# Will this change to a Trainium2 kernel pass its check?

The kernel runs 3 model parts in a row (whispe, codegen350, persimmon) on the 8 cores of one Trainium2 chip. It is written with Tile and Bass and kept as a source tree under src/, which a build step joins into one file. The check builds it, runs it in the instruction-level simulator with the race detector on, and compares the outputs with a reference. The source before the change passes.

## The change

~~~diff
--- a/src/common/finish.py
+++ b/src/common/finish.py
@@ -19,11 +19,12 @@
 def copy_rows(k, out, pair, rows):
     k.nc.vector.tensor_copy(out=out[rows, :WIDE], in_=pair[0][rows, 0, :])
     k.nc.scalar.copy(out=out[rows, WIDE:], in_=pair[1][rows, 0, :])
-def store(k, box, out, first, tiles, after=None):
+def store(k, box, out, first, tiles, after=None, last=False):
     view = out.rearrange("(j r t) c -> j t r c", r=8, t=SLICE)
     for i in range(tiles):
         rows = box[:, i * SLICE : (i + 1) * SLICE, :].rearrange("r t c -> t r c")
-        dma = k.nc.sync.dma_start(out=view[first + i], in_=rows, max_dma_last_dim=ROW)
+        queue = (k.nc.sync, k.nc.scalar)[i % 2 if last else 0]
+        dma = queue.dma_start(out=view[first + i], in_=rows, max_dma_last_dim=ROW)
         if after is not None:
             behind(k, dma, after, "keeps the queues free for an exchange")
 
--- a/src/common/norms.py
+++ b/src/common/norms.py
@@ -32,14 +32,20 @@
         self.mv = k.small.tile([PARTS, 1, 2], F32, name="ln_mv")
         moments_dve(k, self.halves, self.mv[rows, 0, :], rows)
         self.rstd = inverse_deviation(k, self.mv, rows)
-    def write(self, z):
+    def write(self, z, shared=True):
         k, rows, mean, rstd = self.k, self.rows, self.mv[self.rows, 0, 0:1], self.rstd[self.rows, :]
-        shift = k.small.tile([PARTS, 1], F32, name="ln_shift")
-        k.nc.vector.scalar_tensor_tensor(out=shift[rows, :], in0=mean, scalar=-1.0, in1=rstd, op0=ALU.mult, op1=ALU.mult)
-        k.nc.vector.tensor_scalar(
-            out=z[rows, :CHUNK], in0=self.halves[0], scalar1=mean, scalar2=rstd, op0=ALU.subtract, op1=ALU.mult
-        )
-        k.nc.scalar.activation(out=z[rows, CHUNK:], in_=self.halves[1], func=ACT.Identity, bias=shift[rows, :], scale=rstd)
+        if shared:
+            shift = k.small.tile([PARTS, 1], F32, name="ln_shift")
+            k.nc.vector.scalar_tensor_tensor(out=shift[rows, :], in0=mean, scalar=-1.0, in1=rstd, op0=ALU.mult, op1=ALU.mult)
+        for n in range(1 if shared else 2):
+            at = slice(CHUNK * n, CHUNK * (n + 1))
+            k.nc.vector.tensor_scalar(
+                out=z[rows, at], in0=self.halves[n], scalar1=mean, scalar2=rstd, op0=ALU.subtract, op1=ALU.mult
+            )
+        if shared:
+            k.nc.scalar.activation(
+                out=z[rows, CHUNK:], in_=self.halves[1], func=ACT.Identity, bias=shift[rows, :], scale=rstd
+            )
 def gain_bias(k, out, turned, gain, bias, engine):
     if engine == "act":
         k.nc.scalar.activation(out=out, in_=turned, func=ACT.Identity, bias=bias, scale=gain)
--- a/src/persimmon/finish.py
+++ b/src/persimmon/finish.py
@@ -11,5 +11,5 @@
     reduce_rows(k, pair, parts, ROWS, "p.bdn", (k["c.y"],), cols.start)
     copy_rows(k, y[:, cols], pair, ROWS)
     collect(k, k[f"e.p{half}"], y[ROWS, cols])
-    store(k, k[f"e.p{half}"], k.outs[2][:, cols], 0, TILES)
+    store(k, k[f"e.p{half}"], k.outs[2][:, cols], 0, TILES, last=half == 1)
 
--- a/src/persimmon/norm_in.py
+++ b/src/persimmon/norm_in.py
@@ -13,6 +13,7 @@
 def norm(k):
     RowNorm(k, k[f"c.total{ROWS.start}"], ROWS).write(k.take("p.z"))
 def send(k, bank):
-    own, to = k.take("p.zl"), hidden(k, "e.h1", 32)
-    turn_rows(k, "p_turn", bank, own, k["p.z"], ROWS, lambda half: k.exchange.gather_blocks(to, own[:], half))
+    own, to, flat = k.take("p.zl"), hidden(k, "e.h1", 32), "p r b c -> p r (b c)"
+    turn_rows(k, "p_turn", bank, own, k["p.z"], ROWS)
+    k.exchange.gather(to.rearrange(flat), own[:].rearrange("p b c -> p (b c)"))
 
--- a/src/schedule.py
+++ b/src/schedule.py
@@ -67,6 +67,7 @@
     p_norm.widen(k)
     w_out.prepare(k)
     fold = p_fold.Fold(k, 6)
+    warm(k, 5, 12)
     fold.step(4)
     w_out.project(k, w.LEAD, 2)
     fold.step(10)
@@ -76,10 +77,13 @@
     w_out.project(k, w.TRAIL, 0)
     fold.step(10)
     w_out.measure(k, w.TRAIL)
-    w_up.start(k, w.LEAD, "e.h0", 2, 2).run()
+    lead = w_up.start(k, w.LEAD, "e.h0", 2, 2)
+    lead.step(16)
+    lead.store()
+    w_out.send(k, w.TRAIL, 0, "e.h1", "w.hl1", shared=False)
+    lead.run()
+    w_out.keep(k, w.TRAIL)
     k.take("p.scaled")
-    w_out.send(k, w.TRAIL, 2, "e.h1", "w.hl1")
-    w_out.keep(k, w.TRAIL)
     k.stream.run_behind(p_plan.DOWN_LOADS[:2], k["w.arrived0"])
     w_down.run(k, LEAD, (0, 2, 4, 0))
     for j in LEAD:
--- a/src/whispe/out_proj.py
+++ b/src/whispe/out_proj.py
@@ -23,8 +23,8 @@
             nc.tensor.matmul(out, lhsT=mixg[:, r, :], rhs=wo[:, r, cols], start=False, stop=r == 7)
 def measure(k, rows):
     k.live[f"w.norm{rows.start}"] = RowNorm(k, k[f"w.sum{rows.start}"], rows)
-def send(k, rows, bank, landing, hl):
-    k[f"w.norm{rows.start}"].write(k["w.z"])
+def send(k, rows, bank, landing, hl, shared=True):
+    k[f"w.norm{rows.start}"].write(k["w.z"], shared)
     own, to = k.take(hl), hidden(k, landing, rows.stop - rows.start)
     turn_rows(k, "w_turn2", bank, own, k["w.z"], rows, lambda half: k.exchange.gather_blocks(to, own[:], half))
 def keep(k, rows):
~~~

## Review

The diff reorders the second whispe send before the end of the lead up projection, adds a warm, changes a gather and a store queue. This read of src/schedule.py asks what stands before these lines.

~~~text
$ cat -n src/schedule.py | sed -n '1,80p'
1	from src.codegen350 import attend as c_attend
2	from src.codegen350 import config as c
3	from src.codegen350 import down as c_down
4	from src.codegen350 import ffn_up as c_up
5	from src.codegen350 import hand_over as c_hand
6	from src.codegen350 import norm_in as c_norm
7	from src.codegen350 import plan as c_plan
8	from src.codegen350 import qkv as c_qkv
9	from src.codegen350 import rotary as c_rotary
10	from src.common import landing
11	from src.common.norms import EXP_SET
12	from src.common.transpose import warm
13	from src.persimmon import down as p_down
14	from src.persimmon import ffn_up as p_up
15	from src.persimmon import finish as p_finish
16	from src.persimmon import fold as p_fold
17	from src.persimmon import norm_in as p_norm
18	from src.persimmon import plan as p_plan
19	from src.whispe import attend as w_attend
20	from src.whispe import config as w
21	from src.whispe import ffn_down as w_down
22	from src.whispe import ffn_up as w_up
23	from src.whispe import hand_over as w_hand
24	from src.whispe import norm_in as w_norm
25	from src.whispe import out_proj as w_out
26	from src.whispe import plan as w_plan
27	from src.whispe import qkv as w_qkv
28	STAGES = (
29	    "start", "w.norm", "w.qkv", "w.attend", "w.out", "w.up", "w.down", "w.hand", "c.norm", "w.late", "c.qkv", 
30	    "c.attend", "c.up", "c.down", "w.last", "c.hand", "p.norm", "c.late", "p.up", "p.down", "p.finish", "end",
31	)
32	LEAD, TRAIL = range(4), range(4, 6)
33	C_LEAD, C_TRAIL = range(2, 4), range(2)
34	def shards():
35	    return {**w_plan.SHARDS, **c_plan.SHARDS, **p_plan.SHARDS}
36	def buffers(tables):
37	    weights = [*w_plan.WEIGHTS, *c_plan.WEIGHTS, *p_plan.WEIGHTS]
38	    return [*tables, *landing.BUFFERS, *weights, *w_plan.WORK, *c_plan.WORK, *p_plan.WORK]
39	def load(k):
40	    group = []
41	    w_norm.load(k)
42	    for one in (w_qkv.load, w_out.load, w_hand.load, c_norm.load, c_hand.load, p_finish.load):
43	        one(k, group)
44	    k.nc.scalar.preload_act_table_set(EXP_SET)
45	    k.stream.run(w_plan.LOADS[:3])
46	    k.stream.small(k.nc.sync, group)
47	    k.stream.run(w_plan.LOADS[3:] + c_plan.LOADS)
48	    for one in (w_up.load, c_up.load, p_up.load):
49	        one(k)
50	    w_attend.prepare(k)
51	    k.take_rows("w.xl", w.MINE)
52	    k.consts.late()
53	def fold_weights(k, blocks):
54	    for fb in blocks:
55	        p_fold.weights(k, fb)
56	def nothing():
57	    pass
58	def run(k):
59	    w_norm.run(k, w_qkv.Projections(k).step)
60	    k.stream.run(p_plan.UP_LOADS)
61	    k.local_rows(k["w.xl"], k.ins["whispe_x"], w.TILES)
62	    c_rotary.load(k)
63	    p_norm.load(k)
64	    w_attend.run(k)
65	    k.consts.selectors()
66	    c_rotary.tables(k)
67	    p_norm.widen(k)
68	    w_out.prepare(k)
69	    fold = p_fold.Fold(k, 6)
70	    fold.step(4)
71	    w_out.project(k, w.LEAD, 2)
72	    fold.step(10)
73	    w_out.measure(k, w.LEAD)
74	    w_out.send(k, w.LEAD, 4, "e.h0", "w.hl0")
75	    w_out.keep(k, w.LEAD)
76	    w_out.project(k, w.TRAIL, 0)
77	    fold.step(10)
78	    w_out.measure(k, w.TRAIL)
79	    w_up.start(k, w.LEAD, "e.h0", 2, 2).run()
80	    k.take("p.scaled")
~~~

The diff of out_proj.py changes only send. This read of src/whispe/out_proj.py asks what project, keep and prepare touch, and on which engines.

~~~text
$ cat -n src/whispe/out_proj.py | sed -n '1,60p'
1	from src.common.landing import hidden, mixed
2	from src.common.norms import RowNorm
3	from src.common.params import add_row, columns, row
4	from src.common.transpose import BLOCKS, turn_rows
5	from src.common.types import ALU
6	from src.whispe.config import MINE
7	def load(k, group):
8	    row(k, "w.bo", k.ins["whispe_b_o"], group)
9	    columns(k, "w.gm", k.ins["whispe_g_m"], BLOCKS, group)
10	    columns(k, "w.bm", k.ins["whispe_b_m"], BLOCKS, group)
11	def prepare(k):
12	    k.take("w.z")
13	    for name in ("w.hi", "w.lo"):
14	        k.take_rows(name, MINE)
15	def project(k, rows, bank):
16	    nc, wo, mixg = k.nc, k["w.wo"], mixed(k, rows.start, rows.stop)
17	    k.live[f"w.sum{rows.start}"] = pair = k.banks.pair("w_out", bank)
18	    for half, ps in enumerate(pair):
19	        cols, out = slice(512 * half, 512 * (half + 1)), ps[rows, 0, :]
20	        add_row(k, out, "w.bo", cols, start=True, stop=False)
21	        nc.tensor.matmul(out, lhsT=k.consts.ident[:, rows], rhs=k["w.xl"][:, cols], start=False, stop=False)
22	        for r in range(8):
23	            nc.tensor.matmul(out, lhsT=mixg[:, r, :], rhs=wo[:, r, cols], start=False, stop=r == 7)
24	def measure(k, rows):
25	    k.live[f"w.norm{rows.start}"] = RowNorm(k, k[f"w.sum{rows.start}"], rows)
26	def send(k, rows, bank, landing, hl):
27	    k[f"w.norm{rows.start}"].write(k["w.z"])
28	    own, to = k.take(hl), hidden(k, landing, rows.stop - rows.start)
29	    turn_rows(k, "w_turn2", bank, own, k["w.z"], rows, lambda half: k.exchange.gather_blocks(to, own[:], half))
30	def keep(k, rows):
31	    for half, ps in enumerate(k[f"w.sum{rows.start}"]):
32	        cols, x = slice(512 * half, 512 * (half + 1)), ps[rows, 0, :]
33	        k.nc.scalar.copy(out=k["w.hi"][rows, cols], in_=x)
34	        k.nc.vector.tensor_tensor(out=k["w.lo"][rows, cols], in0=x, in1=k["w.hi"][rows, cols], op=ALU.subtract)
~~~

The sends call turn_rows with a bank and, in one case after the change, without the callback. This read of src/common/transpose.py asks about its defaults, its banks and warm.

~~~text
$ cat -n src/common/transpose.py | sed -n '1,80p'
1	BLOCKS = 8
2	def turn(k, out, z, rows, block):
3	    src = z[rows, :].rearrange("t (p k) -> t k p", k=BLOCKS)[:, block, :]
4	    k.nc.tensor.matmul(out, lhsT=src, rhs=k.consts.ident[rows, rows], start=True, stop=True)
5	def turn_rows(k, name, bank, out, z, rows, send=None):
6	    n = rows.stop - rows.start
7	    for half in range(2):
8	        ps = k.banks.f32(name, bank + half)
9	        for i in range(BLOCKS // 2):
10	            turn(k, ps[:, 0, n * i : n * (i + 1)], z, rows, BLOCKS // 2 * half + i)
11	        at = slice(BLOCKS // 2 * half, BLOCKS // 2 * (half + 1))
12	        k.nc.vector.tensor_copy(out=out[:, at, :], in_=ps[:, 0, : n * BLOCKS // 2].rearrange("p (b t) -> p b t", t=n))
13	        if send:
14	            send(half)
15	def warm(k, bank, count):
16	    ps = k.banks.f32("warm", bank)
17	    for _ in range(count):
18	        k.nc.tensor.matmul(ps[:, 0, :], lhsT=k.consts.ones[:, :128], rhs=k.consts.ones[:], start=True, stop=True)
~~~

Project TRAIL holds its sum in the pair at bank 0; the new send turns on banks 0 and 1 before keep reads k["w.sum64"] (out_proj.py line 31). Which file holds the banks class, with f32 and pair, the queue helper behind, and the pools?

~~~text
$ grep -rnE 'def (f32|pair|behind|take|take_rows|moments_dve)|class |tile_pool|psum|PSUM' src
src/main.py:26:    with tc.sbuf_pool(name="arena", bufs=1) as sbuf, tc.sbuf_pool(name="small", bufs=2) as small, tc.psum_pool(name="banks", bufs=1) as psum:
src/main.py:27:        k = Kit(tc, tc.nc, ins, outs, Arena(sbuf, schedule.buffers(TABLES), schedule.STAGES), Banks(psum), small)
src/common/kit.py:3:class Kit:
src/common/kit.py:16:    def take(self, name):
src/common/kit.py:19:    def take_rows(self, name, used):
src/common/arena.py:6:class Buffer:
src/common/arena.py:35:class Arena:
src/common/arena.py:40:    def take(self, name):
src/common/banks.py:4:class Banks:
src/common/banks.py:7:    def f32(self, name, bank, count=1, parts=PARTS):
src/common/banks.py:10:    def pair(self, name, bank):
src/common/stream.py:5:class Load:
src/common/stream.py:9:class Stream:
src/common/order.py:2:def behind(k, later, earlier, why):
src/common/consts.py:5:class Consts:
src/common/attention.py:5:class Attention:
src/common/ffn.py:7:class Up:
src/common/exchange.py:3:class Exchange:
src/common/pipeline.py:3:class Pipeline:
src/common/norms.py:4:def moments_dve(k, chunks, mv, rows):
src/common/norms.py:28:class RowNorm:
src/whispe/qkv.py:8:class Projections:
src/persimmon/fold.py:5:class Fold:
src/build.py:43:class Module:
src/build.py:112:            self.edit(n.lineno, line.index(n.name.encode(), line.index(b"class " if isinstance(n, ast.ClassDef) else b"def ", n.col_offset) + 4), n.name, self.prefix + n.name)
~~~

Does src/common/banks.py release a bank at a later f32 on the same bank, while the old pair is still to be read?

~~~text
$ cat -n src/common/banks.py | sed -n '1,40p'
1	from src.common.types import BF16, F32, PARTS
2	BANK = 2048
3	WIDE = 512
4	class Banks:
5	    def __init__(self, pool):
6	        self.pool = pool
7	    def f32(self, name, bank, count=1, parts=PARTS):
8	        assert 0 <= bank and bank + count <= 8
9	        return self.pool.tile([parts, count, WIDE], F32, offset=bank * BANK, name=name)
10	    def pair(self, name, bank):
11	        return [self.f32(f"{name}{n}", bank + n) for n in range(2)]
12	    def bf16(self, name, bank, shape):
13	        return self.pool.tile(list(shape), BF16, offset=bank * BANK, name=name)
~~~

The banks class decides placement; which scheduler mode the kernel sets is a matter of src/main.py. Does it ask for a manual schedule or a priority order?

~~~text
$ cat -n src/main.py | sed -n '1,60p'
1	from concourse import mybir
2	from src import schedule
3	from src.common import landing
4	from src.common.arena import Arena, Buffer
5	from src.common.banks import Banks
6	from src.common.consts import Consts
7	from src.common.exchange import Exchange, open_exchange
8	from src.common.kit import Kit
9	from src.common.params import ROWS_SHAPE
10	from src.common.pipeline import Pipeline
11	from src.common.stream import Stream
12	from src.common.types import BF16
13	ORDERED = {mybir.EngineType.PE, mybir.EngineType.Activation, mybir.EngineType.DVE, mybir.EngineType.Pool}
14	TABLES = [
15	    Buffer("k.ident", (128, 128), BF16, "start", "end"),
16	    Buffer("k.select", (128, 6, 96), BF16, "start", "end"),
17	    Buffer("k.swap", (128, 128), BF16, "start", "end"),
18	    Buffer("k.mask_q", (128, 128), BF16, "start", "end"),
19	    Buffer("k.mask_k", (128, 128), BF16, "start", "end"),
20	    Buffer("k.ones", (128, 512), BF16, "start", "end"),
21	    Buffer("k.rows", ROWS_SHAPE, BF16, "start", "end"),
22	]
23	def input_shard_spec():
24	    return schedule.shards()
25	def tile_stack_whispe_codegen350_persimmon_kernel(tc, ins, outs):
26	    with tc.sbuf_pool(name="arena", bufs=1) as sbuf, tc.sbuf_pool(name="small", bufs=2) as small, tc.psum_pool(name="banks", bufs=1) as psum:
27	        k = Kit(tc, tc.nc, ins, outs, Arena(sbuf, schedule.buffers(TABLES), schedule.STAGES), Banks(psum), small)
28	        k.stream, k.pipeline = Stream(k), Pipeline(k)
29	        with open_exchange(tc, landing.allocate(k), landing.SENDS) as handle, tc.manual_schedule(engines=ORDERED):
30	            k.exchange = Exchange(k, handle)
31	            k.consts = Consts(k)
32	            schedule.load(k)
33	            schedule.run(k)
~~~

main.py line 29 sets a manual schedule for PE, Activation, DVE and Pool (ORDERED, line 13). What do the docs say of tile offset placement and manual_schedule, and in which file?

~~~text
$ grep -rnE 'manual_schedule|offset=N|offset=.*tile\(|pool\.tile\(.*offset|tile_follow' docs
(library or docs, not printed)
~~~

The docs list names trainium-docs/programming-models/02-tile.md: line 48 starts the rule for offsets and line 184 says that listed engines keep the written order. Do lines 44 to 64 say that a new tile waits for the last use of the older, or that later reads are an error?

~~~text
$ cat -n docs/trainium-docs/programming-models/02-tile.md | sed -n '44,70p'
(library or docs, not printed)
~~~

The first write of a new tile is tied to earlier tiles on its bytes. The section on the manual schedule starts at line 182: does a wait on a later instruction in the same region end in a deadlock?

~~~text
$ cat -n docs/trainium-docs/programming-models/02-tile.md | sed -n '182,215p'
(library or docs, not printed)
~~~

The new warm takes bank 5 and fold works from bank 6. This read of src/persimmon/fold.py asks how many banks the fold holds and whether bank 5 is among them.

~~~text
$ cat -n src/persimmon/fold.py | sed -n '1,60p'
1	from src.common.types import ACT, ALU, F32, PARTS
2	BLOCKS, HALVES = 8, 2
3	def block(k, half, fb):
4	    return k[f"p.wup{2 * half + fb // 4}"][:, fb % 4, :]
5	class Fold:
6	    def __init__(self, k, bank):
7	        self.k, self.row = k, k.banks.pair("p_row", bank)
8	        self.products = self._products()
9	    def _products(self):
10	        k, last = self.k, HALVES * BLOCKS - 1
11	        for i in range(last + 1):
12	            half, fb = divmod(i, BLOCKS)
13	            for n, ps in enumerate(self.row):
14	                k.nc.tensor.matmul(
15	                    ps[:1, 0, :], lhsT=k["p.bm"][:, half, fb : fb + 1], rhs=block(k, half, fb)[:, 512 * n : 512 * (n + 1)],
16	                    start=i == 0, stop=i == last,
17	                )
18	                yield
19	    def step(self, count):
20	        for _ in range(count):
21	            next(self.products, None)
22	    def turn(self, bank):
23	        k, nc, row = self.k, self.k.nc, self.k.take("p.row")
24	        for n, ps in enumerate(self.row):
25	            nc.scalar.copy(out=row[:, 512 * n : 512 * (n + 1)], in_=ps[:1, 0, :])
26	        ps = k.banks.f32("p_column", bank)
27	        for m in range(BLOCKS):
28	            nc.tensor.matmul(
29	                ps[:, 0, m : m + 1], lhsT=row[:, PARTS * m : PARTS * (m + 1)], rhs=k.consts.one[:], start=True, stop=True
30	            )
31	        k.live["p.bias"] = k.small.tile([PARTS, BLOCKS], F32, name="p_bias", bufs=1)
32	        nc.vector.tensor_tensor(out=k["p.bias"][:], in0=ps[:, 0, :BLOCKS], in1=k["p.bup"][:], op=ALU.add)
33	def weights(k, fb):
34	    one, two, part = block(k, 0, fb), block(k, 1, fb), k["p.scaled"]
35	    gains = [k["p.gm32"][:, half, fb : fb + 1] for half in range(HALVES)]
36	    k.nc.scalar.activation(out=part[:, fb % 2, :], in_=two, func=ACT.Copy, scale=gains[1])
37	    k.nc.vector.scalar_tensor_tensor(out=one, in0=one, scalar=gains[0], in1=part[:, fb % 2, :], op0=ALU.mult, op1=ALU.add)
~~~

Lines 48 and 206 of the Tile page bear on both questions: the first write of a tile waits for the last use of tiles written earlier on its bytes, and the order written in a manual region has to be able to run: where the slot wanted by one instruction is freed by nothing but a later one on the same engine, the compile ends in a deadlock. Here two engines would be involved, each waiting for the other. Fold's pair holds banks 6 and 7, so warm on 5 does not meet that pair. Does the build refuse the keep after send on banks 0 and 1?

## Verdict

1. The change sends TRAIL with bank 0 instead of 2, and keep(TRAIL) still comes after it.
2. project(TRAIL, 0) puts w.sum64 in a pair at banks 0 and 1 (schedule.py 76, banks.py 10). keep reads that pair with scalar.copy and vector.tensor_tensor (out_proj.py 33-34). Before, turn_rows used banks 2 and 3, apart from it.
3. Now turn_rows takes banks 0 and 1 (transpose.py 8). Its first matmul there must wait for the last use of the older tile, which is keep's read on DVE.
4. DVE is ordered as written (main.py 13, 29). turn_rows' tensor_copy stands ahead of keep's tensor_tensor and needs the turn matmul; the matmul needs keep. This is a cycle, and the heaviest risk: it fires, so the build finds a deadlock.
5. Fold holds 6 and 7, so warm on 5 does not meet it.
6. write(shared=False) writes both halves of w.z on DVE and reads the same sum; persimmon's write keeps shared=True.
7. Left open, weighed lighter: whether the single gather into e.h1 meets a remote reader, the warm's older tiles on bank 5, and the scalar queue stores. None of them undoes the cycle of step 4.

Forecast: deadlock.

## The check

~~~text
tile_stack_whispe_codegen350_persimmon.py: 43 modules, 1329 lines
E   concourse.bass_interp.DeadlockException: Deadlock detected!
E   Tile p_wdn0_997 (needed by I-998, InstDMACopy from src/common/stream.py:16) is waiting for a slot of tag 'offset=33408 bytes=8192 bufs=1 align_bytes=32' of pool 'arena' (bufs=1); live tiles on the bytes of that tag's free slots: w_z_795.
E   Tile w_turn2_956 (needed by I-957, InstMatmult from src/common/transpose.py:4) is waiting for a slot of tag 'offset=0 bytes=2048 bufs=1 align_bytes=32' of pool 'banks' (bufs=1); all of that tag's slots are held by w_out0_884.
E   If the tiles on a line above must be live at the same time, raise bufs= for their tag or give some of them another tag.
E   If tiles on the same bytes must be live at the same time, give one of them other bytes, for example with offset= or a larger ring window.
Core 0 deadlocked waiting for tile slot p_wdn0_997 (space=SB, bytes=1048576, tag=Some("offset=33408 bytes=8192 bufs=1 align_bytes=32_arena_95")) in I-998
Core 0 deadlocked waiting for tile slot w_turn2_956 (space=PSUM, bytes=262144, tag=Some("offset=0 bytes=2048 bufs=1 align_bytes=32_banks_101")) in I-957
(cores stuck: [0]; every core's waits and its program are in check.log)
1 failed
~~~

## Finding the cause

The output names w_turn2 (transpose.py line 4) waiting for a slot at offset 0 held by w_out0, and p_wdn0 waiting for bytes held by w_z. Does check.log list further waits, such as the engine heads that stand in the way?

~~~text
$ grep -rnE 'w_turn2|w_out0|w_z_|waiting for|blocked' check.log
2:Core 0, ins I-958, InstMatmult from src/common/transpose.py:4 deadlocked waiting for instruction I-957, InstMatmult from src/common/transpose.py:4 to start in instruction I-958
3:Core 0, ins I-959, InstMatmult from src/common/transpose.py:4 deadlocked waiting for instruction I-957, InstMatmult from src/common/transpose.py:4 to start in instruction I-959
4:Core 0, ins I-959, InstMatmult from src/common/transpose.py:4 deadlocked waiting for instruction I-958, InstMatmult from src/common/transpose.py:4 to start in instruction I-959
5:Core 0, ins I-960, InstMatmult from src/common/transpose.py:4 deadlocked waiting for instruction I-958, InstMatmult from src/common/transpose.py:4 to start in instruction I-960
6:Core 0, ins I-960, InstMatmult from src/common/transpose.py:4 deadlocked waiting for instruction I-957, InstMatmult from src/common/transpose.py:4 to start in instruction I-960
7:Core 0, ins I-960, InstMatmult from src/common/transpose.py:4 deadlocked waiting for instruction I-959, InstMatmult from src/common/transpose.py:4 to start in instruction I-960
8:Core 0, ins I-961, InstTensorCopy from src/common/transpose.py:12 deadlocked waiting for instruction I-958, InstMatmult from src/common/transpose.py:4 to complete in instruction I-961
9:Core 0, ins I-961, InstTensorCopy from src/common/transpose.py:12 deadlocked waiting for instruction I-960, InstMatmult from src/common/transpose.py:4 to complete in instruction I-961
10:Core 0, ins I-961, InstTensorCopy from src/common/transpose.py:12 deadlocked waiting for instruction I-957, InstMatmult from src/common/transpose.py:4 to complete in instruction I-961
11:Core 0, ins I-961, InstTensorCopy from src/common/transpose.py:12 deadlocked waiting for instruction I-959, InstMatmult from src/common/transpose.py:4 to complete in instruction I-961
12:Core 0, ins I-962, InstRemoteDMABroadcastHostgenTriggerAnt from src/common/exchange.py:8 deadlocked waiting for instruction I-961, InstTensorCopy from src/common/transpose.py:12 to complete in instruction I-962
13:Core 0, ins I-963, InstRemoteWaitInc from src/common/exchange.py:11 deadlocked waiting for instruction I-962, InstRemoteDMABroadcastHostgenTriggerAnt from src/common/exchange.py:8 to complete in instruction I-963
14:Core 0, ins I-965, InstMatmult from src/common/transpose.py:4 deadlocked waiting for instruction I-960, InstMatmult from src/common/transpose.py:4 to start in instruction I-965
15:Core 0, ins I-966, InstMatmult from src/common/transpose.py:4 deadlocked waiting for instruction I-965, InstMatmult from src/common/transpose.py:4 to start in instruction I-966
16:Core 0, ins I-967, InstMatmult from src/common/transpose.py:4 deadlocked waiting for instruction I-966, InstMatmult from src/common/transpose.py:4 to start in instruction I-967
17:Core 0, ins I-967, InstMatmult from src/common/transpose.py:4 deadlocked waiting for instruction I-965, InstMatmult from src/common/transpose.py:4 to start in instruction I-967
[cut]
~~~

A cure by moving the turn to bank 2 puts its tile on the bytes of w_up0. Which places in src use the w_up name or order loads behind w.arrived0?

~~~text
$ grep -rnE '"w_up"|run_behind|arrived|banks\.(f32|pair|bf16)\(' src
src/schedule.py:87:    k.stream.run_behind(p_plan.DOWN_LOADS[:2], k["w.arrived0"])
src/schedule.py:109:    k.stream.run_behind(p_plan.DOWN_LOADS[2:], k["c.arrived"])
src/schedule.py:111:        w_down.send(k, j, k["c.arrived"])
src/schedule.py:146:    w_hand.to_output(k, w.TRAIL, TRAIL, k["p.arrived"])
src/schedule.py:147:    c_hand.to_output(k, c.LEAD, C_LEAD, k["p.arrived"])
src/common/transpose.py:8:        ps = k.banks.f32(name, bank + half)
src/common/transpose.py:16:    ps = k.banks.f32("warm", bank)
src/common/stream.py:13:    def run_behind(self, loads, earlier):
src/common/attention.py:23:        ps = k.banks.f32(f"{self.tag}_s", self._next("s"), self.wide)
src/common/attention.py:35:        ps = k.banks.f32(f"{self.tag}_row", self.banks["row"])
src/common/attention.py:44:        ps = k.banks.f32(f"{self.tag}_st", self._next("st"))
src/common/attention.py:63:        ps = k.banks.f32(f"{self.tag}_av", self.banks["av"])
src/common/ffn.py:17:            ps = [k.banks.f32(f"{self.name}{i}", self.bank + first // per + i) for i in range(group // per)]
src/common/pipeline.py:15:                pair = pairs_at.get(bank) or k.banks.pair(name, bank)
src/whispe/ffn_up.py:15:        k.live[f"w.arrived{rows.start}"] = scale_block(k, h, kb, k["w.gm"], k["w.bm"])
src/whispe/ffn_up.py:17:    return Up(k, "w_up", h, k["w.wup"], positions, bank, group, emit, before)
src/whispe/norm_in.py:28:    ps = k.banks.f32("w_turn", 4 + fb % 4)
src/whispe/hand_over.py:8:    k.live[f"w.total{rows.start}"] = pair = k.banks.pair("w_sum", bank)
src/whispe/out_proj.py:17:    k.live[f"w.sum{rows.start}"] = pair = k.banks.pair("w_out", bank)
src/whispe/qkv.py:15:                self.ps[x] = k.banks.f32(f"w_{x}", half + 2 * i)
src/whispe/qkv.py:30:    ps = k.banks.f32("w_v", bank)
src/persimmon/ffn_up.py:12:        ps = [k.banks.f32("p_up", first // 2 + i) for i in range(2)]
src/persimmon/ffn_up.py:17:                k.live["p.arrived"] = nc.tensor.matmul(
src/persimmon/fold.py:7:        self.k, self.row = k, k.banks.pair("p_row", bank)
src/persimmon/fold.py:26:        ps = k.banks.f32("p_column", bank)
src/persimmon/finish.py:9:    cols, pair = slice(1024 * half, 1024 * (half + 1)), k.banks.pair("p_sum", 4 + 2 * half)
src/codegen350/hand_over.py:8:    k.live[f"c.total{rows.start}"] = pair = k.banks.pair("c_sum", bank)
src/codegen350/rotary.py:16:        ps = k.banks.bf16("c_angle", 6 + i, [PARTS, TILES, PARTS])
src/codegen350/rotary.py:22:    ps = k.banks.f32("c_swap", bank)
src/codegen350/qkv.py:9:    ps = [k.banks.f32(f"c_{x}", bank + i) for i, x in enumerate("qkv")]
src/codegen350/qkv.py:11:        k.live["c.arrived"] = scale_block(k, h, kb, k["c.ga"], k["c.ba"])
src/codegen350/qkv.py:27:    nc, vt, v = k.nc, k.banks.bf16("c_vt", bank, [PARTS, TILES, PARTS]), k["c.v"]
~~~

The semaphore pool has 30 entries (landing.py line 13), and persimmon now takes one fewer. Where does the library name the sems and wait_inc?

~~~text
$ grep -rnE 'def wait_inc|def collective|never (waited|used)|unused|every semaphore|sems[:=]' lib/concourse/tile.py
(library or docs, not printed)
~~~

The printed part of check.log shows the start of the chain: tensor copy I-961 of transpose.py line 12 waits for turns I-957 to I-960, and the later turns from I-965 on wait behind I-960. For the cure, ffn.py lines 16 to 29 give group one banks 2 and 3, already drained by lead.store, and group two 4 and 5. Does the turn on bank 2 pass?

The message names w_turn2_956, first written by matmul I-957 (transpose.py line 4), waiting for the bytes at PSUM offset 0, held by w_out0_884. That tile is half of w.sum64, put on banks 0 and 1 by w_out.project(k, w.TRAIL, 0). Its last readers are in w_out.keep(k, w.TRAIL) (out_proj.py lines 33 and 34), written after the send. DVE is in ordered mode (main.py lines 13 and 29): keep's tensor_tensor stands behind tensor_copy I-961, which waits for turn I-957, which waits for keep. The wait of p_wdn0 for w_z follows from it, since the stuck turns read w.z. The changed line is the send of TRAIL with bank 0 in place of 2.

~~~diff
--- a/src/schedule.py
+++ b/src/schedule.py
@@ -80,7 +80,7 @@
     lead = w_up.start(k, w.LEAD, "e.h0", 2, 2)
     lead.step(16)
     lead.store()
-    w_out.send(k, w.TRAIL, 0, "e.h1", "w.hl1", shared=False)
+    w_out.send(k, w.TRAIL, 2, "e.h1", "w.hl1", shared=False)
     lead.run()
     w_out.keep(k, w.TRAIL)
     k.take("p.scaled")
~~~

The build likely orders the kernel: the turns on banks 2 and 3 wait for the two Gelu reads that lead.store() wrote ahead of them, group two runs on banks 4 and 5, and keep reads banks 0 and 1 freely. The early send, warm, single gather and split stores stay. The check likely passes.

~~~text
tile_stack_whispe_codegen350_persimmon.py: 43 modules, 1329 lines
Relative error of output 0 in the simulator: 3.462e-03
Relative error of output 1 in the simulator: 4.902e-03
Relative error of output 2 in the simulator: 5.746e-03
1 passed
~~~

## Why

In src/schedule.py the change sent TRAIL with bank 0, so turn_rows placed w_turn2 on PSUM banks 0 and 1. Those banks held the w_out pair, w.sum64, which w_out.keep(k, w.TRAIL), written after the send, still had to read. DVE is in ORDERED in src/main.py: keep's tensor_tensor stood behind tensor copy I-961, which waited for turn I-957, which waited for the slot held by w_out0_884, whose reads in keep were still to come. Tile's scheduler stopped the build with this deadlock, naming both tiles. With the single edit of bank 0 to bank 2, and the rest of the change kept, the check passed. In these runs, turning TRAIL onto the banks of its own sum failed where keep came after the send, whereas turning it onto banks 2 and 3 held.

Read before the verdict: src/schedule.py:1-80, src/whispe/out_proj.py:1-60, src/common/transpose.py:1-80, src/common/banks.py:1-40, src/main.py:1-60, docs/trainium-docs/programming-models/02-tile.md:44-70, docs/trainium-docs/programming-models/02-tile.md:182-215, src/persimmon/fold.py:1-60.
